# Will this change to a Trainium2 kernel pass its check?

The kernel runs 3 model parts in a row (opt350, modernb, gemma1b) on the 8 cores of one Trainium2 chip. It is written with Tile and Bass and kept as a source tree under src/, which a build step joins into one file. The check builds it, runs it in the instruction-level simulator with the race detector on, and compares the outputs with a reference. The source before the change passes.

## The change

~~~diff
--- a/src/common/lifetimes.py
+++ b/src/common/lifetimes.py
@@ -1,60 +1,60 @@
 STEPS = 281
 LIFE = {
-    "a_gate": (185, 189),
-    "a_h2": (181, 189),
-    "a_hid": (185, 190),
+    "a_gate": (185, 187),
+    "a_h2": (181, 187),
+    "a_hid": (185, 188),
     "a_mix": (0, 181),
-    "a_mixs": (0, 169),
+    "a_mixs": (0, 167),
     "a_n_c": (182, 185),
     "a_n_sq": (183, 185),
     "a_n_var": (184, 185),
-    "a_p": (162, 167),
-    "a_pT": (167, 167),
-    "a_part": (190, 190),
-    "a_parts": (0, 192),
-    "a_q": (155, 162),
-    "a_sm_max": (162, 162),
-    "a_sm_sum": (162, 162),
-    "a_x": (169, 181),
-    "a_x2": (181, 192),
-    "a_yT": (192, 203),
+    "a_p": (161, 165),
+    "a_pT": (165, 165),
+    "a_part": (188, 188),
+    "a_parts": (0, 199),
+    "a_q": (158, 161),
+    "a_sm_max": (161, 161),
+    "a_sm_sum": (161, 161),
+    "a_x": (167, 181),
+    "a_x2": (181, 199),
+    "a_yT": (199, 206),
     "b_gate": (249, 262),
-    "b_h2": (241, 248),
+    "b_h2": (240, 248),
     "b_hall": (0, 262),
     "b_hid": (249, 268),
-    "b_mix": (0, 241),
+    "b_mix": (0, 240),
     "b_mixs": (0, 232),
     "b_n_c": (242, 248),
-    "b_n_sq": (244, 248),
+    "b_n_sq": (245, 248),
     "b_n_var": (246, 248),
     "b_p": (215, 230),
     "b_pT": (217, 232),
     "b_part": (262, 268),
     "b_parts": (0, 272),
-    "b_q": (173, 227),
+    "b_q": (169, 227),
     "b_sm_max": (215, 227),
     "b_sm_sum": (215, 230),
-    "b_x2": (241, 272),
+    "b_x2": (240, 272),
     "b_yT": (272, 274),
-    "causal": (0, 105),
+    "causal": (0, 106),
     "causalT": (0, 113),
     "eps1e-05": (0, 246),
     "eps1e-06": (0, 278),
-    "g_acc": (245, 245),
-    "g_diag": (240, 240),
+    "g_acc": (244, 244),
+    "g_diag": (239, 239),
     "g_f": (276, 279),
-    "g_gains": (197, 237),
+    "g_gains": (195, 237),
     "g_gate": (269, 269),
-    "g_h": (203, 234),
+    "g_h": (206, 234),
     "g_hid": (269, 271),
-    "g_kT": (94, 239),
-    "g_kn": (93, 172),
+    "g_kT": (89, 238),
+    "g_kn": (88, 177),
     "g_last": (276, 281),
-    "g_mixb": (245, 247),
-    "g_mx": (240, 243),
-    "g_n1_sq": (208, 209),
-    "g_n1_t": (211, 211),
-    "g_n1_var": (209, 211),
+    "g_mixb": (244, 247),
+    "g_mx": (239, 241),
+    "g_n1_sq": (207, 211),
+    "g_n1_t": (212, 212),
+    "g_n1_var": (211, 212),
     "g_n2_sq": (250, 252),
     "g_n2_t": (253, 253),
     "g_n2_var": (252, 253),
@@ -64,117 +64,117 @@
     "g_n4_sq": (277, 278),
     "g_n4_t": (279, 279),
     "g_n4_var": (278, 279),
-    "g_ones": (197, 279),
+    "g_ones": (195, 279),
     "g_out": (281, 281),
-    "g_p": (243, 245),
+    "g_p": (241, 244),
     "g_pall": (0, 281),
     "g_part": (271, 271),
     "g_parts": (0, 276),
     "g_pay": (247, 258),
-    "g_qk": (237, 239),
-    "g_qkv": (234, 245),
+    "g_qk": (237, 238),
+    "g_qkv": (234, 244),
     "g_qn": (237, 237),
-    "g_qn_var": (236, 237),
-    "g_qsq": (234, 236),
+    "g_qn_var": (235, 237),
+    "g_qsq": (234, 235),
     "g_rope": (237, 237),
     "g_rows": (281, 281),
-    "g_s": (243, 243),
-    "g_sum": (245, 245),
-    "g_top": (240, 240),
-    "g_top2": (240, 240),
-    "g_v": (174, 245),
+    "g_s": (241, 241),
+    "g_sum": (244, 244),
+    "g_top": (239, 239),
+    "g_top2": (239, 239),
+    "g_v": (179, 244),
     "g_vcols": (0, 237),
-    "g_vrows": (0, 52),
-    "g_wd": (198, 271),
-    "g_wg": (198, 269),
-    "g_wk": (100, 234),
-    "g_wo": (186, 247),
-    "g_wq": (100, 234),
-    "g_wu": (198, 269),
-    "g_wv": (100, 234),
-    "g_x": (203, 255),
+    "g_vrows": (0, 40),
+    "g_wd": (208, 271),
+    "g_wg": (208, 269),
+    "g_wk": (97, 234),
+    "g_wo": (197, 247),
+    "g_wq": (97, 234),
+    "g_wu": (208, 269),
+    "g_wv": (97, 234),
+    "g_x": (206, 255),
     "g_y": (247, 255),
     "ident": (0, 281),
-    "identf": (0, 240),
-    "m_band": (0, 162),
-    "m_cs": (66, 212),
+    "identf": (0, 239),
+    "m_band": (0, 161),
+    "m_cs": (75, 204),
     "m_cs_in": (0, 0),
-    "m_cs_rows": (0, 66),
-    "m_csa": (67, 155),
-    "m_csq": (67, 214),
-    "m_hall0": (0, 205),
-    "m_hall1": (0, 207),
+    "m_cs_rows": (0, 75),
+    "m_csa": (76, 158),
+    "m_csq": (76, 214),
+    "m_hall0": (0, 210),
+    "m_hall1": (0, 213),
     "m_hall2": (0, 214),
-    "m_k": (131, 227),
-    "m_line": (147, 213),
-    "m_ln_c": (123, 200),
-    "m_ln_sq": (124, 200),
-    "m_ln_var": (127, 200),
-    "m_mask0": (67, 216),
-    "m_mask1": (67, 221),
-    "m_mask2": (67, 227),
-    "m_pay": (122, 200),
-    "m_raw": (148, 214),
+    "m_k": (130, 227),
+    "m_line": (141, 205),
+    "m_ln_c": (123, 194),
+    "m_ln_sq": (125, 194),
+    "m_ln_var": (126, 194),
+    "m_mask0": (76, 216),
+    "m_mask1": (76, 221),
+    "m_mask2": (76, 227),
+    "m_pay": (122, 194),
+    "m_raw": (142, 214),
     "m_rows": (274, 274),
     "m_stack": (0, 227),
-    "m_t1": (148, 214),
-    "m_t2": (148, 214),
+    "m_t1": (142, 214),
+    "m_t2": (142, 214),
     "m_turn": (0, 214),
-    "m_v": (131, 232),
+    "m_v": (130, 232),
     "m_vcols": (0, 248),
-    "m_vrows": (0, 51),
-    "m_wd": (74, 268),
-    "m_wg": (74, 262),
-    "m_wk": (68, 210),
-    "m_wo": (74, 241),
-    "m_wq": (68, 214),
-    "m_wu": (74, 262),
-    "m_wv": (68, 213),
-    "m_x": (122, 241),
-    "o_bv": (0, 38),
-    "o_h": (55, 140),
-    "o_hall0": (0, 73),
-    "o_hall1": (0, 98),
-    "o_hall2": (0, 154),
-    "o_hb": (59, 176),
-    "o_hid": (60, 161),
+    "m_vrows": (0, 39),
+    "m_wd": (80, 268),
+    "m_wg": (80, 262),
+    "m_wk": (77, 203),
+    "m_wo": (80, 240),
+    "m_wq": (77, 214),
+    "m_wu": (80, 262),
+    "m_wv": (77, 205),
+    "m_x": (122, 240),
+    "o_bv": (0, 47),
+    "o_h": (38, 136),
+    "o_hall0": (0, 64),
+    "o_hall1": (0, 92),
+    "o_hall2": (0, 147),
+    "o_hb": (46, 166),
+    "o_hid": (48, 153),
     "o_inv": (21, 115),
     "o_k0": (0, 111),
     "o_k1": (0, 113),
-    "o_ln_c": (56, 180),
-    "o_ln_sq": (57, 180),
-    "o_ln_var": (58, 180),
-    "o_max": (9, 105),
-    "o_max2": (87, 110),
-    "o_mix0": (0, 55),
-    "o_mix1": (0, 81),
-    "o_mix2": (0, 126),
+    "o_ln_c": (41, 178),
+    "o_ln_sq": (42, 178),
+    "o_ln_var": (44, 178),
+    "o_max": (9, 106),
+    "o_max2": (99, 110),
+    "o_mix0": (0, 38),
+    "o_mix1": (0, 79),
+    "o_mix2": (0, 124),
     "o_mixs": (8, 115),
     "o_pT": (14, 115),
-    "o_part": (73, 161),
+    "o_part": (64, 153),
     "o_q0": (0, 111),
     "o_q1": (0, 113),
     "o_recv0": (0, 117),
-    "o_recv1": (0, 125),
-    "o_recv2": (0, 176),
-    "o_res": (26, 126),
-    "o_rows": (180, 251),
+    "o_recv1": (0, 129),
+    "o_recv2": (0, 166),
+    "o_res": (26, 124),
+    "o_rows": (178, 251),
     "o_v": (0, 115),
-    "o_vcols": (0, 180),
+    "o_vcols": (0, 178),
     "o_vrows": (0, 5),
-    "o_wdown": (53, 161),
-    "o_wk": (0, 37),
-    "o_wo": (1, 126),
-    "o_wq": (0, 36),
-    "o_wup": (53, 154),
-    "o_wv": (0, 38),
-    "o_xT": (0, 38),
+    "o_wdown": (36, 153),
+    "o_wk": (0, 45),
+    "o_wo": (1, 124),
+    "o_wq": (0, 43),
+    "o_wup": (36, 147),
+    "o_wv": (0, 47),
+    "o_xT": (0, 47),
     "o_xs0": (0, 4),
     "o_xs1": (0, 28),
     "o_xs2": (0, 31),
     "o_yT": (117, 251),
-    "o_z": (55, 177),
+    "o_z": (38, 168),
     "ones": (0, 278),
-    "onesf": (0, 240),
+    "onesf": (0, 239),
 }
 
--- a/src/common/mm.py
+++ b/src/common/mm.py
@@ -1,7 +1,8 @@
 from src.common.kernel import ACT, ALU
 def group(k, out, pairs):
     for i, (lhs, rhs) in enumerate(pairs):
-        k.nc.tensor.matmul(out, lhsT=lhs, rhs=rhs, start=i == 0, stop=i == len(pairs) - 1)
+        last = k.nc.tensor.matmul(out, lhsT=lhs, rhs=rhs, start=i == 0, stop=i == len(pairs) - 1)
+    return last
 def copy(k, out, in_, turn=0):
     if turn % 2 == 0:
         k.nc.vector.tensor_copy(out, in_)
--- a/src/common/order.py
+++ b/src/common/order.py
@@ -1,6 +1,7 @@
 from typing import NamedTuple
 PE, DVE, ACT = 0, 1, 2
 SLACK = 500
+CLOCK = 1.6
 EXCHANGE = 5500
 class Cost(NamedTuple):
     pe: float = 0
@@ -8,7 +9,7 @@
     act: float = 0
     lat: float | None = 0
 def mm(count, n):
-    return count * max(30, n / 2.4 + 4)
+    return 80 + count * max(32, n / CLOCK + 4)
 def vec(n, ops=1):
     return ops * (n + 130) / 0.96
 def act(n, ops=1):
--- a/src/common/stream.py
+++ b/src/common/stream.py
@@ -7,7 +7,7 @@
 ALL = slice(None)
 class Stream:
     def __init__(self, k):
-        self.k, self.tiles, self.turn, self.clock = k, {}, 0, 13000
+        self.k, self.tiles, self.turn, self.clock, self.gates = k, {}, 0, 13000, {}
         self.ring = [k.tc.alloc_semaphore(f"stream{i}") for i in range(RING)]
     def small(self, tile, parts, queue):
         sem = self._next()
@@ -28,12 +28,14 @@
                     after = None
                 for where, src in parts:
                     k.nc.sync.dma_start(out=t[where], in_=src).then_inc(sem, 16)
-    def stage(self, loads):
+    def note(self, name, inst):
+        self.gates.setdefault(name, inst)
+    def stage(self, loads, gate=None):
         size = 0
         for name, shape, parts in loads:
             size += shape[0] * shape[1] * shape[2] * 2 * (shape[3] if len(shape) > 3 else 1)
         yield Cost(lat=0)
-        self.load(loads)
+        self.load(loads, self.gates.get(gate))
         self.clock = max(self.clock, self.k.now()) + size / RATE
         yield Cost(lat=self.clock - self.k.now())
     def __getitem__(self, name):
--- a/src/opt350/ffn.py
+++ b/src/opt350/ffn.py
@@ -10,7 +10,8 @@
     for j in range(c.FT):
         yield Cost(cost(8, c.CH), vec(c.CH) if j % 2 == 0 else 0, act(c.CH) if j % 2 else 0, None if j < c.FT - 1 else 0)
         ps = k.psum(tag, [P, 8, c.OWN])
-        mm.group(k, ps[:], [(w[:, m, j * P : (j + 1) * P], hall[:, :, m, :]) for m in range(c.KT)])
+        first = mm.group(k, ps[:], [(w[:, m, j * P : (j + 1) * P], hall[:, :, m, :]) for m in range(c.KT)])
+        k.stream.note(f"o.ffn{ch}", first)
         mm.add_column(k, hid[:, j, :], ps[:].rearrange("p r a -> p (r a)"), col(k, "opt350_b_up", j), j, relu=True)
     w = k.stream["o_wdown"]
     part = k.sbuf("o_part", [P, 8, c.KT, c.OWN])
--- a/src/opt350/finish.py
+++ b/src/opt350/finish.py
@@ -7,7 +7,7 @@
     nc = k.nc
     yield Cost(cost(8, c.KT * c.OWN), vec(c.KT * c.OWN), 0, 100)
     ps = k.psum(tag, [P, c.KT * c.OWN])
-    mm.group(k, ps[:], [(k.consts.ident[:], s.recv[ch][:, r, :]) for r in range(8)])
+    k.stream.note(f"o.end{ch}", mm.group(k, ps[:], [(k.consts.ident[:], s.recv[ch][:, r, :]) for r in range(8)]))
     z = k.sbuf("o_z", [P, c.KT, c.OWN])
     nc.vector.tensor_tensor(out=z[:].rearrange("p m a -> p (m a)"), in0=ps[:], in1=s.hb[ch][:].rearrange("p m a -> p (m a)"), op=ALU.add)
     y = s.yT[ch] = k.sbuf("o_yT", [P, c.KT, c.OWN])
--- a/src/opt350/project.py
+++ b/src/opt350/project.py
@@ -8,7 +8,8 @@
     yield Cost(cost(64, c.OWN), vec(c.KT * c.OWN), 0, 100)
     ps = k.psum(tag, [P, c.KT, c.OWN])
     for m in range(c.KT):
-        mm.group(k, ps[:, m, :], [(w[:, r, m * P : (m + 1) * P], mix[:, r, :]) for r in range(8)])
+        last = mm.group(k, ps[:, m, :], [(w[:, r, m * P : (m + 1) * P], mix[:, r, :]) for r in range(8)])
+    k.stream.note(f"o.proj{ch}", last)
     z = k.sbuf("o_z", [P, c.KT, c.OWN])
     nc.vector.tensor_tensor(out=z[:], in0=ps[:], in1=s.res[ch][:], op=ALU.add)
     h = s.h[ch] = k.sbuf("o_h", [P, c.KT, c.OWN])
--- a/src/schedule.py
+++ b/src/schedule.py
@@ -42,11 +42,11 @@
     p.add("g.ffn", lambda: g_ffn.run(k, g), ["g.proj", "L.gffn"], tail=20)
     p.add("g.end", lambda: g_fin.run(k, g), ["g.ffn"], tail=8)
 def loads(k, p):
-    def add(name, make, after=(), at=0):
-        p.add("L." + name, lambda: k.stream.stage(make(k.ins)), after, tail=200, at=at)
+    def add(name, make, after=(), gate=None):
+        p.add("L." + name, lambda: k.stream.stage(make(k.ins), gate), [*after, *([gate] if gate else [])], tail=200)
     add("wo", lambda ins: o_plan.late_loads(ins)[:1])
     add("ffn", lambda ins: o_plan.late_loads(ins)[1:], ["L.wo"])
-    add("m1", lambda ins: m_plan.loads(ins)[:3], ["L.ffn"])
+    add("m1", lambda ins: m_plan.loads(ins)[:3], ["L.ffn"], "o.ffn0")
     add("m2", lambda ins: m_plan.loads(ins)[3:], ["L.m1"])
     add("gk", lambda ins: g_plan.cache_loads(ins, "k"), ["L.m2"])
     add("gqkv", g_plan.qkv_loads, ["L.gk"])
~~~

## Review

The diff alters Stream in src/common/stream.py: it adds a gates dictionary, a note method and a gate argument to stage. This look reads the whole file. What does load do with the instruction passed as its second argument, and which semaphores does the ring give to successive loads?

~~~text
$ cat -n src/common/stream.py | sed -n '1,60p'
1	from concourse import mybir
2	from src.common.kernel import BF16
3	from src.common.order import Cost
4	BEHIND = mybir.DependencyInfo(mybir.DependencyClass.Sync, mybir.DependencyReason.DATA)
5	RING = 16
6	RATE = 230
7	ALL = slice(None)
8	class Stream:
9	    def __init__(self, k):
10	        self.k, self.tiles, self.turn, self.clock = k, {}, 0, 13000
11	        self.ring = [k.tc.alloc_semaphore(f"stream{i}") for i in range(RING)]
12	    def small(self, tile, parts, queue):
13	        sem = self._next()
14	        with self.k.tc.tile_critical(name="small", done={(sem, 16 * len(parts)): [tile]}):
15	            for where, src in parts:
16	                queue.dma_start(out=tile[where], in_=src).then_inc(sem, 16)
17	    def _next(self):
18	        self.turn += 1
19	        return self.ring[self.turn % RING]
20	    def load(self, loads, after=None):
21	        k = self.k
22	        for name, shape, parts in loads:
23	            t = self.tiles[name] = k.sbuf(name, shape, BF16)
24	            sem = self._next()
25	            with k.tc.tile_critical(name=f"load_{name}", done={(sem, 16 * len(parts)): [t]}):
26	                if after is not None:
27	                    k.tc.add_manual_dep(k.tc.active_crit_inst, after.ins.name, BEHIND, reason="stream gate")
28	                    after = None
29	                for where, src in parts:
30	                    k.nc.sync.dma_start(out=t[where], in_=src).then_inc(sem, 16)
31	    def stage(self, loads):
32	        size = 0
33	        for name, shape, parts in loads:
34	            size += shape[0] * shape[1] * shape[2] * 2 * (shape[3] if len(shape) > 3 else 1)
35	        yield Cost(lat=0)
36	        self.load(loads)
37	        self.clock = max(self.clock, self.k.now()) + size / RATE
38	        yield Cost(lat=self.clock - self.k.now())
39	    def __getitem__(self, name):
40	        return self.tiles[name]
41	def tiled(ins, name, cols=None, rows=128):
42	    w = ins[name][:, :] if cols is None else ins[name][:, cols]
43	    return w.rearrange("(m p) c -> p m c", p=rows)
44	def cut(ins, name, buf, tiles, cols, width=256):
45	    parts = []
46	    for lo in range(0, cols, width):
47	        c = slice(lo, min(lo + width, cols))
48	        parts.append(((ALL, ALL, c), tiled(ins, name, c)))
49	    return (buf, [128, tiles, cols], parts)
~~~

Line 5 and lines 17 to 30 show that load adds a manual dependency of the first load's critical section on the instruction passed, and takes ring semaphores 16 in rotation by call order. The diff passes gate names in src/schedule.py, so this look reads that file. Which loads and gates follow one another, and do any callers still pass at?

~~~text
$ cat -n src/schedule.py | sed -n '1,80p'
1	from concourse.mybir import EngineType as E
2	from src.common import consts
3	from src.common.order import Schedule
4	from src.gemma1b import attention as g_att, cache as g_cache, config as g_config, ffn as g_ffn, finish as g_fin
5	from src.gemma1b import inputs as g_in, plan as g_plan, project as g_proj, qkv as g_qkv, tables as g_tab
6	from src.modernb import bulk as m_bulk, config as m_config, finish as m_fin, head as m_head, inputs as m_in
7	from src.modernb import keys as m_keys, plan as m_plan, post as m_post, tables as m_tab
8	from src.opt350 import attention as o_att, config as o_config, ffn as o_ffn, finish as o_fin, inputs as o_in
9	from src.opt350 import plan as o_plan, project as o_proj, qkv as o_qkv
10	ENGINES = {E.PE, E.Activation, E.DVE, E.Pool}
11	class State:
12	    def __init__(self):
13	        self.res, self.mixs, self.mix, self.h, self.hb = {}, {}, {}, {}, {}
14	        self.hall, self.recv, self.yT, self.post = {}, {}, {}, {}
15	        self.x2, self.h2, self.hid, self.parts = {}, {}, {}, {}
16	def begin(k, o, m):
17	    k.pid = k.nc.partition_id()
18	    k.stream.load(o_plan.first_loads(k.ins))
19	    consts.build(k)
20	    consts.columns(k, "o_v", o_config.VECTORS, k.nc.scalar)
21	    o_qkv.setup(k, o)
22	    consts.columns(k, "m_v", m_config.VECTORS, k.nc.scalar)
23	    consts.columns(k, "g_v", g_config.VECTORS, k.nc.scalar)
24	    m_tab.start(k, m)
25	def chain(k, p, o, m, g):
26	    p.add("o.in0", lambda: o_in.run(k, o, 0), tail=146, at=3000)
27	    p.add("o.cols", lambda: consts.turn(k, "o_v"), ["o.in0"], tail=143)
28	    p.add("o.qkv0", lambda: o_qkv.run(k, o, 0), ["o.cols"], tail=142, at=6000)
29	    p.add("o.att0", lambda: o_att.run(k, o, 0), ["o.qkv0"], tail=138)
30	    p.add("o.proj0", lambda: o_proj.run(k, o, 0, "c"), ["o.att0", "o.res0", "L.wo"], tail=125)
31	    p.add("o.ffn0", lambda: o_ffn.run(k, o, 0, "c"), ["o.proj0", "L.ffn"], tail=114)
32	    p.add("o.end0", lambda: o_fin.run(k, o, 0, "c"), ["o.ffn0"], tail=100)
33	    p.add("m.in0", lambda: m_in.run(k, m, o.yT[0], 0, "c"), ["o.end0", "m.tab", "m.cols"], tail=95)
34	    p.add("m.keys0", lambda: m_keys.keys(k, m, 0, "c"), ["m.in0", "L.m1"], tail=86)
35	    p.add("m.qa", lambda: m_keys.head_queries(k, m, "c"), ["m.keys0"], tail=80)
36	    p.add("m.head", lambda: m_head.run(k, m, "c"), ["m.qa"], tail=79)
37	    p.add("m.post", lambda: m_post.head(k, m, "c"), ["m.head", "L.m2"], tail=70)
38	    p.add("g.in", lambda: g_in.run(k, g, m.post["a"]), ["m.post", "g.tab"], tail=51)
39	    p.add("g.qkv", lambda: g_qkv.run(k, g), ["g.in", "L.gqkv"], tail=48)
40	    p.add("g.att", lambda: g_att.run(k, g), ["g.qkv", "g.cache", "L.gv"], tail=41)
41	    p.add("g.proj", lambda: g_proj.run(k, g), ["g.att", "L.go"], tail=32)
42	    p.add("g.ffn", lambda: g_ffn.run(k, g), ["g.proj", "L.gffn"], tail=20)
43	    p.add("g.end", lambda: g_fin.run(k, g), ["g.ffn"], tail=8)
44	def loads(k, p):
45	    def add(name, make, after=(), at=0):
46	        p.add("L." + name, lambda: k.stream.stage(make(k.ins)), after, tail=200, at=at)
47	    add("wo", lambda ins: o_plan.late_loads(ins)[:1])
48	    add("ffn", lambda ins: o_plan.late_loads(ins)[1:], ["L.wo"])
49	    add("m1", lambda ins: m_plan.loads(ins)[:3], ["L.ffn"])
50	    add("m2", lambda ins: m_plan.loads(ins)[3:], ["L.m1"])
51	    add("gk", lambda ins: g_plan.cache_loads(ins, "k"), ["L.m2"])
52	    add("gqkv", g_plan.qkv_loads, ["L.gk"])
53	    add("gv", lambda ins: g_plan.cache_loads(ins, "v"), ["L.gqkv", "g.cache"])
54	    add("go", g_plan.out_loads, ["L.gv"])
55	    add("gffn", g_plan.ffn_loads, ["L.go"])
56	def fill(k, p, o, m, g):
57	    for ch in (1, 2):
58	        p.add(f"o.in{ch}", lambda ch=ch: o_in.run(k, o, ch), at=9000 + 2000 * ch, tail=119 - ch)
59	        p.add(f"o.qkv{ch}", lambda ch=ch: o_qkv.run(k, o, ch), [f"o.in{ch}", "o.qkv0"], tail=116 - ch)
60	        p.add(f"o.att{ch}", lambda ch=ch: o_att.run(k, o, ch), [f"o.qkv{ch}", f"o.att{ch - 1}"], tail=112 - ch)
61	        p.add(f"o.proj{ch}", lambda ch=ch: o_proj.run(k, o, ch, "st"), [f"o.att{ch}", f"o.res{ch}", f"o.proj{ch - 1}"], tail=114 - ch)
62	        p.add(f"o.ffn{ch}", lambda ch=ch: o_ffn.run(k, o, ch, "st"), [f"o.proj{ch}", f"o.ffn{ch - 1}"], tail=(113, 88)[ch - 1])
63	        p.add(f"o.end{ch}", lambda ch=ch: o_fin.run(k, o, ch, "st"), [f"o.ffn{ch}", f"o.end{ch - 1}"], tail=74 - ch)
64	        p.add(f"m.in{ch}", lambda ch=ch: m_in.run(k, m, o.yT[ch], ch, "st"), [f"o.end{ch}", "m.in0"], tail=69 - ch)
65	        p.add(f"m.keys{ch}", lambda ch=ch: m_keys.keys(k, m, ch, "st"), [f"m.in{ch}", "m.keys0"], tail=60 - ch)
66	        p.add(f"m.qb{ch}", lambda ch=ch: m_keys.bulk_queries(k, m, ch, "st"), [f"m.keys{ch}", "m.qb0"], tail=55 - ch)
67	    for ch in range(3):
68	        p.add(f"o.res{ch}", lambda ch=ch: o_in.residual(k, o, ch), [f"o.in{ch}", "o.cols"], tail=120)
69	    p.add("m.cols", lambda: consts.turn(k, "m_v"), ["o.qkv0"], tail=110)
70	    p.add("g.cols", lambda: consts.turn(k, "g_v"), ["o.qkv0"], tail=100)
71	    p.add("g.tab", lambda: g_tab.run(k, g), ["g.cols"], tail=60)
72	    p.add("m.tab", lambda: m_tab.run(k, m), ["o.qkv0"], tail=105)
73	    p.add("g.cache", lambda: g_cache.run(k, g), ["L.gk"], tail=62, at=50000)
74	    p.add("m.qb0", lambda: m_keys.bulk_queries(k, m, 0, "st"), ["m.head"], tail=55)
75	    p.add("m.bulk", lambda: m_bulk.run(k, m), ["m.qb1", "m.qb2"], tail=53)
76	    p.add("o.rows", lambda: o_fin.rows(k, o, "s"), ["o.end2"], tail=20)
77	    p.add("o.out", lambda: k.exchange.rows_out("o_out", o_config.PIECE, k.outs[0]), ["o.rows"], tail=12)
78	    p.add("m.proj", lambda: m_post.bulk_project(k, m, "st"), ["m.bulk"], tail=38)
79	    p.add("m.ffn", lambda: m_post.bulk_ffn(k, m, "st"), ["m.proj"], tail=27)
80	    p.add("m.sum", lambda: m_post.bulk_total(k, m, "st"), ["m.ffn"], tail=13)
~~~

Lines 45 to 55 chain the loads, and no add call of lines 47 to 55 passes at; the diff gates only m1, behind job o.ffn0, whose line 31 waits for L.ffn. Schedule is imported from src/common/order.py, whose cost constants the diff also alters. How does Schedule select a job and advance the step number that lifetimes.py counts?

~~~text
$ cat -n src/common/order.py | sed -n '1,80p'
1	from typing import NamedTuple
2	PE, DVE, ACT = 0, 1, 2
3	SLACK = 500
4	EXCHANGE = 5500
5	class Cost(NamedTuple):
6	    pe: float = 0
7	    dve: float = 0
8	    act: float = 0
9	    lat: float | None = 0
10	def mm(count, n):
11	    return count * max(30, n / 2.4 + 4)
12	def vec(n, ops=1):
13	    return ops * (n + 130) / 0.96
14	def act(n, ops=1):
15	    return ops * (n + 220) / 1.2
16	class Stage:
17	    def __init__(self, k, name, make, after, rank):
18	        self.k, self.name, self.make, self.after, self.rank = k, name, make, after, rank
19	        self.steps = self.cost = None
20	        self.ready = self.end = 0
21	        self.done = False
22	    def advance(self):
23	        with self.k.nc.named_scope(self.name):
24	            if self.steps is None:
25	                self.steps = self.make()
26	            self.cost = next(self.steps, None)
27	class Schedule:
28	    def __init__(self, k):
29	        self.k, self.stages, self.free = k, {}, [0.0, 0.0, 0.0]
30	        self.clock = 0.0
31	        k.now = lambda: self.clock
32	    def add(self, name, make, after=(), tail=0, at=0):
33	        s = self.stages[name] = Stage(self.k, name, make, tuple(after), -tail)
34	        s.ready = at
35	    def _begin(self, s, e):
36	        return max(s.ready, self.free[e])
37	    def _starts(self, s):
38	        used = [e for e in (PE, DVE, ACT) if s.cost[e]]
39	        return max([s.ready] + [self.free[e] for e in used[:1]])
40	    def _fits(self, s, others):
41	        for o in others:
42	            for e in (PE, DVE, ACT):
43	                if s.cost[e] and o.cost[e] and self._begin(s, e) + s.cost[e] > self._begin(o, e) + SLACK:
44	                    return False
45	        return True
46	    def _pick(self, open_):
47	        best, before = open_[0], [open_[0]]
48	        for s in open_[1:]:
49	            if self._starts(s) < self._starts(best) and self._fits(s, before):
50	                return s
51	            before.append(s)
52	        return best
53	    def _trace(self, s):
54	        c, begin = s.cost, self._begin(s, PE) if s.cost.pe else s.ready
55	        ends = [begin]
56	        if c.pe:
57	            self.free[PE] = begin + c.pe
58	            ends.append(self.free[PE])
59	        for e in (DVE, ACT):
60	            if c[e]:
61	                first = max(begin + (min(c.pe, 1000) if c.pe else 0), self.free[e])
62	                self.free[e] = first + c[e]
63	                ends.append(self.free[e])
64	        s.end = max([s.end, *ends]) + (c.lat or 0)
65	        s.ready = begin if c.lat is None else s.end
66	        self.clock = begin
67	        s.advance()
68	        if s.cost is None:
69	            s.ready = s.end
70	    def run(self):
71	        waiting, open_ = list(self.stages.values()), []
72	        while waiting or open_:
73	            for s in list(waiting):
74	                if all(self.stages[a].done for a in s.after):
75	                    s.ready = s.end = self.clock = max([s.ready] + [self.stages[a].ready for a in s.after])
76	                    s.advance()
77	                    waiting.remove(s)
78	                    if s.cost is None:
79	                        s.done = True
80	                    else:
~~~

Lines 35 to 67 show that step costs enter the choice of the next step, and line 74 starts a job only once its prerequisites are done; how the step number is counted is not in those lines. LIFE changes in the diff and load allocates through k.sbuf. Where are LIFE, STEPS and the step counter consumed, and where are sbuf and the arena defined?

~~~text
$ grep -rnE 'LIFE|STEPS|lifetimes|arena|Arena|def sbuf|def psum|\.step\b|\.end0|EXCHANGE|\.now\(' src
src/opt350/project.py:4:from src.common.order import EXCHANGE, Cost, mm as cost, vec
src/opt350/project.py:19:    yield Cost(lat=EXCHANGE)
src/opt350/finish.py:4:from src.common.order import EXCHANGE, Cost, act, mm as cost, vec
src/opt350/finish.py:22:    yield Cost(lat=EXCHANGE)
src/opt350/attention.py:3:from src.common.order import EXCHANGE, Cost, act, mm as cost, vec
src/opt350/attention.py:73:    yield Cost(lat=EXCHANGE)
src/opt350/ffn.py:4:from src.common.order import EXCHANGE, Cost, act, mm as cost, vec
src/opt350/ffn.py:25:    yield Cost(lat=EXCHANGE)
src/main.py:4:from src.common.arena import Arena, size_of
src/main.py:22:        k.arena = Arena(pool, banks, buffers)
src/gemma1b/project.py:4:from src.common.order import EXCHANGE, Cost, mm as cost, vec
src/gemma1b/project.py:25:    yield Cost(lat=EXCHANGE)
src/gemma1b/ffn.py:3:from src.common.order import EXCHANGE, Cost, act, mm as cost, vec
src/gemma1b/ffn.py:25:    yield Cost(lat=EXCHANGE)
src/modernb/inputs.py:4:from src.common.order import EXCHANGE, Cost, vec
src/modernb/inputs.py:20:    yield Cost(lat=EXCHANGE)
src/modernb/head.py:3:from src.common.order import EXCHANGE, Cost, act, mm as cost, vec
src/modernb/head.py:32:    yield Cost(lat=EXCHANGE)
src/modernb/bulk.py:3:from src.common.order import EXCHANGE, Cost, act, mm as cost, vec
src/modernb/bulk.py:41:    yield Cost(lat=EXCHANGE)
src/modernb/finish.py:3:from src.common.order import EXCHANGE, Cost, mm as cost, vec
src/modernb/finish.py:10:    yield Cost(lat=EXCHANGE)
src/modernb/post.py:4:from src.common.order import EXCHANGE, Cost, act, mm as cost, vec
src/modernb/post.py:50:    yield Cost(lat=EXCHANGE)
src/modernb/post.py:57:    yield Cost(lat=EXCHANGE)
src/modernb/post.py:69:    yield Cost(lat=EXCHANGE)
src/schedule.py:32:    p.add("o.end0", lambda: o_fin.run(k, o, 0, "c"), ["o.ffn0"], tail=100)
src/schedule.py:33:    p.add("m.in0", lambda: m_in.run(k, m, o.yT[0], 0, "c"), ["o.end0", "m.tab", "m.cols"], tail=95)
src/common/arena.py:3:from src.common.lifetimes import LIFE, STEPS
src/common/arena.py:24:        lo, hi = LIFE.get(name, (0, STEPS))
src/common/arena.py:25:        items.append((name, size, 0, STEPS) if size <= SMALL else (name, size, lo, hi + REST))
src/common/arena.py:39:class Arena:
src/common/arena.py:49:    def sbuf(self, name, shape, dtype):
src/common/arena.py:52:    def psum(self, tag, shape, dtype):
src/common/stream.py:37:        self.clock = max(self.clock, self.k.now()) + size / RATE
src/common/stream.py:38:        yield Cost(lat=self.clock - self.k.now())
src/common/lifetimes.py:1:STEPS = 281
src/common/lifetimes.py:2:LIFE = {
src/common/order.py:4:EXCHANGE = 5500
src/common/kernel.py:9:        self.arena = self.consts = self.stream = self.exchange = None
(51 lines in all)
~~~

The grep answered: LIFE is consumed at lines 24 and 25 of src/common/arena.py, which also defines sbuf, psum and Arena; no step counter was shown beside STEPS. This look follows those lines. How are tiles placed, which memory may two tiles share, and does sharing rest on LIFE or on something the Tile framework tracks?

~~~text
$ cat -n src/common/arena.py | sed -n '1,75p'
1	from random import Random
2	from src.common.kernel import F32
3	from src.common.lifetimes import LIFE, STEPS
4	LIMIT = 207 * 1024
5	ALIGN = 64
6	SMALL = 128
7	REST = 4
8	TRIES = 160
9	BANKS = {"c": 2, "s": 2, "st": 2, "pv": 1, "row": 1}
10	def _pack(items):
11	    placed, where = [], {}
12	    for name, size, lo, hi in items:
13	        spot = 0
14	        for o, e in sorted((o, o + s) for o, s, a, b in placed if a <= hi and lo <= b):
15	            if spot + size <= o:
16	                break
17	            spot = max(spot, e)
18	        placed.append((spot, size, lo, hi))
19	        where[name] = spot
20	    return where, max(o + s for o, s, _, _ in placed)
21	def pack(sizes):
22	    items = []
23	    for name, size in sizes.items():
24	        lo, hi = LIFE.get(name, (0, STEPS))
25	        items.append((name, size, 0, STEPS) if size <= SMALL else (name, size, lo, hi + REST))
26	    noise, best = Random(1), None
27	    for turn in range(TRIES):
28	        key = lambda x: -x[1] * (x[3] - x[2] if turn % 2 else 1) * (1 + turn % 8 * noise.random() / 4)
29	        found = _pack(sorted(items, key=key))
30	        if best is None or found[1] < best[1]:
31	            best = found
32	    assert best[1] <= LIMIT, f"{best[1]} bytes"
33	    return best[0]
34	def size_of(shape, dtype):
35	    size = 4 if dtype == F32 else 2
36	    for n in shape[1:]:
37	        size *= n
38	    return size
39	class Arena:
40	    def __init__(self, sbuf_pool, psum_pool, buffers):
41	        self.pool, self.banks, self.plan = sbuf_pool, psum_pool, buffers
42	        self.place()
43	    def place(self):
44	        self.where = pack({n: -(-self.size(n) // ALIGN) * ALIGN * self.slots(n) for n in self.plan})
45	    def size(self, name):
46	        return self.plan[name][0] if isinstance(self.plan[name], tuple) else self.plan[name]
47	    def slots(self, name):
48	        return self.plan[name][1] if isinstance(self.plan[name], tuple) else 1
49	    def sbuf(self, name, shape, dtype):
50	        assert size_of(shape, dtype) <= self.size(name), f"{name}: {size_of(shape, dtype)} bytes, planned {self.size(name)}"
51	        return self.pool.tile([*shape], dtype, name=name, tag=name, bufs=self.slots(name), offset=self.where[name])
52	    def psum(self, tag, shape, dtype):
53	        return self.banks.tile([*shape], dtype, name=f"ps_{tag}", tag=tag, bufs=BANKS[tag])
~~~

Arena lines 10 to 33 and 49 to 51 answer: a tile gets a fixed offset, and it may overlap tiles whose intervals do not meet its own, where tiles above 128 bytes get 4 added to the last step and smaller ones span all steps; tracking was not shown. Hazards named: overlapped bytes, missing gate waits, ring reuse, sync engine blocking. Which code issues on load's queue, sync, loads with a gate, or builds the pool?

~~~text
$ grep -rnE 'nc\.sync|stream\.(load|small|stage|note)|add_manual_dep|tile_pool|TileContext|tile_critical|BEHIND|wait_ge|then_inc|alloc_semaphore|clear|mm\.group' src
src/opt350/project.py:11:        mm.group(k, ps[:, m, :], [(w[:, r, m * P : (m + 1) * P], mix[:, r, :]) for r in range(8)])
src/opt350/finish.py:10:    mm.group(k, ps[:], [(k.consts.ident[:], s.recv[ch][:, r, :]) for r in range(8)])
src/opt350/attention.py:44:    mm.group(k, s.pv[rows, 0, :], [(s.v[:, b, rows], u.pT[:, b, :]) for b in range(n)])
src/opt350/attention.py:45:    mm.group(k, s.pv[rows, 1, :], [(k.consts.ones[:, 0 : c.HD], u.pT[:, b, :]) for b in range(n)])
src/opt350/ffn.py:13:        mm.group(k, ps[:], [(w[:, m, j * P : (j + 1) * P], hall[:, :, m, :]) for m in range(c.KT)])
src/opt350/ffn.py:22:            mm.group(k, ps[:, i, :], [(w[:, j, cols], hid[:, j, :]) for j in range(c.FT)])
src/opt350/qkv.py:14:    k.stream.small(s.bv, [(slice(0, 1), k.ins["opt350_b_v"][:].unsqueeze(0))], k.nc.scalar)
src/opt350/qkv.py:21:    mm.group(k, ps[:], [(w["o_wq"][:, m, :], s.xT[:, m, cols]) for m in range(c.KT)])
src/opt350/qkv.py:27:    mm.group(k, ps[:], [(w["o_wk"][:, m, :], s.xT[:, m, cols]) for m in range(c.KT)])
src/opt350/qkv.py:36:        mm.group(k, ps[:, i, :], pairs + [(k.consts.ones[0:1, :], s.bv[:])])
src/gemma1b/project.py:11:        mm.group(k, ps[:, m, :], [(w[:, 2 * h + e, m * P : (m + 1) * P], s.mix[:, e, :, h]) for h in range(c.HEADS) for e in range(2)])
src/gemma1b/finish.py:9:    mm.group(k, ps[:], [(k.consts.ident[:], s.parts[:, r, :]) for r in range(8)])
src/gemma1b/finish.py:23:    nc.sync.dma_start(out=k.outs[2][:, :], in_=rows[:].rearrange("p m q -> p (m q)"))
src/gemma1b/attention.py:9:            mm.group(k, past[:, q, b, :], [(s.kT[:, q, e, b, :], s.qk[:, 0:4, e, q]) for e in range(2)])
src/gemma1b/attention.py:10:        mm.group(k, new[:, q, :], [(s.qk[:, 4, e, q : q + 1].broadcast_to([P, P]), s.qk[:, 0:4, e, q]) for e in range(2)])
src/gemma1b/attention.py:53:            mm.group(k, ps[:, e, q, :], [(v[:, q, b, e * P : (e + 1) * P], p[:, q, b, :]) for b in range(c.BT)])
src/gemma1b/ffn.py:12:            mm.group(k, out, [(w[name][:, m, j * P : j * P + n], s.hall[:, :, 2 * m : 2 * m + 2]) for m in range(c.KT)])
src/gemma1b/ffn.py:21:        mm.group(k, ps[:, m, :], [(w["g_wd"][0:n, j, m * P : (m + 1) * P], hid[0:n, j, :]) for j, n in enumerate(c.FTILES)])
src/gemma1b/qkv.py:14:        mm.group(k, ps[:, i, :], [(w[name][:, m, j * P : (j + 1) * P], s.h[:, m, own]) for m in range(c.KT)])
src/gemma1b/qkv.py:22:    mm.group(k, total[:], [(k.consts.ones[:], sq[:, :, e, :]) for e in range(2)])
src/modernb/tables.py:12:    k.stream.small(s.cs_in, parts, nc.scalar)
src/modernb/bulk.py:31:        mm.group(k, out[x * 64 : x * 64 + 64], pairs)
src/modernb/post.py:12:        mm.group(k, ps[:, m, :], [(w[0:r, j, i, cols], mix(r, j, i)) for j in range(4) for i, r in enumerate((128, 64))])
src/modernb/post.py:26:            mm.group(k, ps[:], [(w[buf][:, m, cols], h(m)) for m in range(c.KT)])
src/modernb/post.py:33:    mm.group(k, out, pairs)
src/modernb/post.py:36:    mm.group(k, ps[:], [(k.consts.ident[:], s.parts[name][:, r, :]) for r in range(8)])
src/modernb/keys.py:29:        mm.group(k, ps[:, i], [(w["m_wk"][:, m, cols], hall[:, :, m].rearrange("p r g a -> p g r a")) for m in range(c.KT)])
src/modernb/keys.py:35:    mm.group(k, ps[:], [(flat[:, m, :], w["m_wv"][:, m, :]) for m in range(c.KT)])
src/modernb/keys.py:43:        mm.group(k, ps[:, i], [(k.stream["m_wq"][:, m, cols], hall[:, 0:4, m, 0, :]) for m in range(c.KT)])
src/modernb/keys.py:54:        mm.group(k, ps[:, i], [(k.stream["m_wq"][:, m, cols], hall[:, :, m, bass.ds(s.half, 1), :].rearrange("p r g a -> p (r g) a")) for m in range(c.KT)])
src/schedule.py:18:    k.stream.load(o_plan.first_loads(k.ins))
src/schedule.py:46:        p.add("L." + name, lambda: k.stream.stage(make(k.ins)), after, tail=200, at=at)
src/common/stream.py:4:BEHIND = mybir.DependencyInfo(mybir.DependencyClass.Sync, mybir.DependencyReason.DATA)
src/common/stream.py:11:        self.ring = [k.tc.alloc_semaphore(f"stream{i}") for i in range(RING)]
src/common/stream.py:14:        with self.k.tc.tile_critical(name="small", done={(sem, 16 * len(parts)): [tile]}):
src/common/stream.py:16:                queue.dma_start(out=tile[where], in_=src).then_inc(sem, 16)
src/common/stream.py:25:            with k.tc.tile_critical(name=f"load_{name}", done={(sem, 16 * len(parts)): [t]}):
src/common/stream.py:27:                    k.tc.add_manual_dep(k.tc.active_crit_inst, after.ins.name, BEHIND, reason="stream gate")
src/common/stream.py:30:                    k.nc.sync.dma_start(out=t[where], in_=src).then_inc(sem, 16)
src/common/consts.py:48:    k.stream.small(rows, parts, queue)
(41 lines in all)
~~~

No other nc.sync site in src appeared beyond stream.py line 30 and gemma1b/finish.py line 23, the pool builder was not matched, and no wait_ge is among the printed lines; stream.small has three src call sites. The critical section of stream.py lines 25 to 30 decides gate and ring. Where does the library treat done, manual dependencies and explicit tile offsets?

~~~text
$ grep -rnE 'def tile_critical|def add_manual_dep|active_crit_inst|def tile\(|overlap|\bdone\b.*(sem|crit)|def _crit|critical.*(deadlock|cycle|priority)|offset: int|def tile_pool' lib/concourse
(library or docs, not printed)
~~~

The grep pointed to lib/concourse/tile_rust.pyi, with tile_critical at line 849, add_manual_dep at 675 and tile offset at 128. Open hazards remain: LIFE overlap, gate reversal, ring semaphore reuse, and the sync order. This look reads around line 849: what does a critical section wait for, and how does done treat a semaphore used again?

~~~text
$ cat -n lib/concourse/tile_rust.pyi | sed -n '846,925p'
(library or docs, not printed)
~~~

The stub lines gave signatures and did not show how waits or done counts work, so every hazard stays open. The docs pages on Tile may state it for critical sections, manual dependencies and explicit offsets. Which pages and lines describe done, semaphores reused by critical sections, tiles at overlapping offsets, and manual dependencies?

~~~text
$ grep -rnE 'done=|\bdone\b.*semaphore|tile_critical|add_manual_dep|offset=|manual dep|share bytes|same bytes|program order|priority' docs
(library or docs, not printed)
~~~

The grep pointed to docs/trainium-docs/programming-models/02-tile.md: line 48 makes an explicit-offset tile's first write wait for earlier users of its bytes; line 62 warns of one cyclic case; line 110 says scheduling may reorder. This look reads there. What governs a semaphore shared by sections, and what governs instruction order?

~~~text
$ cat -n docs/trainium-docs/programming-models/02-tile.md | sed -n '108,182p'
(library or docs, not printed)
~~~

Lines 147 to 161 answer that done counts start at section entry and, on a listed semaphore, a section's increment waits for the previous section's count, increments from other cores aside (line 174); line 110 lets the default scheduler reorder but keeps dependencies. A new hazard follows from the changed costs: jobs interleave differently on tags such as o_ln_c and m_raw. How many slots do they have, where are they allocated, and is a manual schedule used?

~~~text
$ grep -rnE 'manual_schedule|issue_after|_ln|ln_c|_var\b|"o_z|"o_h"|"o_part|"m_raw|"m_line|"m_t1|"m_pay|"o_hid|_sq"|"o_yT|"o_hb|"o_res"' src
src/opt350/inputs.py:16:    r = k.sbuf("o_res", [P, c.KT, c.OWN])
src/opt350/project.py:12:    z = k.sbuf("o_z", [P, c.KT, c.OWN])
src/opt350/project.py:14:    h = s.h[ch] = k.sbuf("o_h", [P, c.KT, c.OWN])
src/opt350/project.py:15:    yield from norms.norm(k, "o_ln", z[:], h[:], c.KT, c.OWN, c.D, c.EPS, col(k, "opt350_g_a", 0, c.KT), col(k, "opt350_b_a", 0, c.KT), tag)
src/opt350/project.py:17:    hb = s.hb[ch] = k.sbuf("o_hb", [P, c.KT, c.OWN])
src/opt350/plan.py:19:    "o_res": (OWN, 3),
src/opt350/plan.py:30:    "o_z": (OWN, 2),
src/opt350/plan.py:31:    "o_ln_c": (OWN, 2),
src/opt350/plan.py:32:    "o_ln_sq": (OWN, 2),
src/opt350/plan.py:33:    "o_ln_var": (c.OWN * 4, 2),
src/opt350/plan.py:34:    "o_h": (OWN, 3),
src/opt350/plan.py:35:    "o_hb": (OWN, 3),
src/opt350/plan.py:36:    "o_hid": c.FT * c.CH * 2,
src/opt350/plan.py:37:    "o_part": c.KT * c.CH * 2,
src/opt350/plan.py:38:    "o_yT": (OWN, 3),
src/opt350/finish.py:11:    z = k.sbuf("o_z", [P, c.KT, c.OWN])
src/opt350/finish.py:13:    y = s.yT[ch] = k.sbuf("o_yT", [P, c.KT, c.OWN])
src/opt350/finish.py:14:    yield from norms.norm(k, "o_ln", z[:], y[:], c.KT, c.OWN, c.D, c.EPS, col(k, "opt350_g_m", 0, c.KT), col(k, "opt350_b_m", 0, c.KT), tag)
src/opt350/ffn.py:9:    hid = k.sbuf("o_hid", [P, c.FT, c.CH])
src/opt350/ffn.py:16:    part = k.sbuf("o_part", [P, 8, c.KT, c.OWN])
src/gemma1b/plan.py:26:    "g_qn_var": 40,
src/gemma1b/plan.py:50:    BUFFERS |= {_name + "_sq": _n * 2, _name + "_var": 64, _name + "_t": _n * 4}
src/modernb/inputs.py:14:    pay = k.sbuf("m_pay", [P, n + (c.KT * 4 if ch == 0 else 0)])
src/modernb/inputs.py:18:    yield from norms.norm(k, "m_ln", x, h, c.KT, c.OWN, c.D, c.EPS, col(k, "modernb_g_a", 0, c.KT), tag=tag)
src/modernb/plan.py:28:    "m_ln_c": (OWN, 2),
src/modernb/plan.py:29:    "m_ln_sq": (OWN, 2),
src/modernb/plan.py:30:    "m_ln_var": (c.OWN * 4, 2),
src/modernb/plan.py:31:    "m_pay": (OWN + 48, 2),
src/modernb/plan.py:32:    "m_line": (c.KT * 256, 2),
src/modernb/plan.py:33:    "m_raw": (512, 2),
src/modernb/plan.py:34:    "m_t1": 1024,
src/modernb/plan.py:54:    for _name in ("x2", "h2", "n_c", "n_sq", "yT"):
src/modernb/plan.py:58:    BUFFERS[f"{_p}_n_var"] = _n * 4
src/modernb/keys.py:9:    raw = k.sbuf("m_raw", [P, 2, n])
src/modernb/keys.py:11:    t1, t2 = k.sbuf("m_t1", [P, 2, n], F32), k.sbuf("m_t2", [P, 2, n], F32)
src/modernb/keys.py:23:    line = k.sbuf("m_line", [P, c.KT, 2, 8, c.PIECE])
src/schedule.py:85:    with k.tc.manual_schedule(engines=ENGINES):
src/common/lifetimes.py:9:    "a_n_sq": (183, 185),
src/common/lifetimes.py:10:    "a_n_var": (184, 185),
src/common/lifetimes.py:28:    "b_n_sq": (244, 248),
(70 lines in all)
~~~

The grep answered: o_ln_c, o_z, m_raw and m_ln_c have two slots, m_t1 one; the printed lines allocate o_z, m_raw and m_t1 and only pass the prefixes o_ln and m_ln to norms.norm, and schedule.py line 85 sets a manual schedule for ENGINES. The gate becomes active through stream.py line 27, and the earlier library grep put add_manual_dep at tile_rust.pyi line 675. Which argument waits, and what types are accepted?

~~~text
$ cat -n lib/concourse/tile_rust.pyi | sed -n '640,715p'
(library or docs, not printed)
~~~

The stub lines 671 to 682 answer that a Sync dependency holds from_inst back until the instruction named by the string to_name is finished, except in some cases: both sides on the PE array, a to_name that is a send given local_sem= or a then_inc DMA of GpSimd, or a side that stands for a block(), branch or loop; for a section without done=, a later instruction that reads its output on every path is to be named. None of these fits a sync-queue section with done= behind a matmul, so stream.py line 27 makes the first load's section wait for the matmul. Nothing fires in the lines read; packed size, remote transfers and the exact step numbers were not opened. Does the check agree that the changed kernel passes?

## Verdict

1. The change gates the first m1 load behind an o.ffn0 matmul, alters the matmul cost and alters many LIFE entries, so order and addresses change.
2. Gate: schedule.py line 31 puts o.ffn0 behind L.ffn, and the new prerequisite puts L.m1 behind o.ffn0. The gate is recorded before use. As none of the exceptions in stub lines 671 to 682 fits, the first load's section waits for the matmul, so stream.py line 27 has the right direction. No reverse wait was seen.
3. Ring: load order in schedule.py lines 47 to 55 is kept. For semaphores listed in done= and incremented from this core, page 02-tile.md line 157 makes an increment wait for the previous section's count, which closes the reuse of sixteen semaphores.
4. Overlap: arena.py lines 14 to 25 separate intervals, with 4 added to the last step of tiles above 128 bytes; 02-tile.md line 48 adds waits for earlier users of the bytes. The LIFE bounds were compared at a few entries: new bounds coincide at o_hall0 and o_part (64), o_recv2 and o_hb (166), a_x2 and a_yT (199). This was sampled, not replayed, so it stays partly open.
5. Slots: o_z and o_ln_c have two; psum depth and norm steps were not replayed. Open, likely harmless.
6. Memory: arena.py line 32 refuses above the limit. g_wo, g_wd, g_wg and g_wu start later, while g_wq, g_wk and g_wv start at 97 instead of 100; sizes were not summed. Open.
7. Remote transfers were not read. The risk that weighs most is a stale LIFE interval; the sampled entries agree, so the kernel likely passes.

Forecast: passes.

## The check

~~~text
tile_stack_opt350_modernb_gemma1b.py: 40 modules, 1719 lines
Relative error of output 0 in the simulator: 6.195e-03
Relative error of output 1 in the simulator: 8.964e-03
Relative error of output 2 in the simulator: 1.198e-02
1 passed
~~~

## What the pass rests on

The check answered: the kernel passed, and src now holds the changed lifetimes. The choice weighed most is the separation of LIFE intervals at arena.py line 14, since fixed offsets then decide who shares bytes. From the docs grep, line 48 of 02-tile.md states the overlap rule. What happens when a tile is written on another tile's bytes?

~~~text
$ cat -n docs/trainium-docs/programming-models/02-tile.md | sed -n '44,68p'
(library or docs, not printed)
~~~

This look is on LIFE intervals for weights of the modernb stage, where the m1 gate delays the loads. The ffn weights m_wd, m_wg and m_wu have long intervals in the diff. Which source lines load and read them, and what sizes does the plan give them?

~~~text
$ grep -rnE 'm_w[dgu]|"m_wo"|"g_kn"|g_kT|"o_w(up|down|q|k|v)"|"o_xT"' src
src/opt350/plan.py:9:    "o_wq": c.KT * 256,
src/opt350/plan.py:10:    "o_wk": c.KT * 256,
src/opt350/plan.py:11:    "o_wv": c.KT * 256,
src/opt350/plan.py:13:    "o_wup": c.KT * c.FT * 256,
src/opt350/plan.py:14:    "o_wdown": c.FT * c.D * 2,
src/opt350/plan.py:18:    "o_xT": c.KT * c.T * 2,
src/opt350/plan.py:53:    return [x_tiles(ins, 0), of("w_q", "o_wq"), of("w_k", "o_wk"), of("w_v", "o_wv"), x_tiles(ins, 1), x_tiles(ins, 2)]
src/opt350/plan.py:57:        cut(ins, "opt350_w_up", "o_wup", c.KT, c.FT * 128),
src/opt350/plan.py:58:        cut(ins, "opt350_w_down", "o_wdown", c.FT, c.D),
src/opt350/ffn.py:7:    w = k.stream["o_wup"]
src/opt350/ffn.py:16:    w = k.stream["o_wdown"]
src/opt350/qkv.py:7:    s.xT = k.sbuf("o_xT", [P, c.KT, c.T])
src/opt350/qkv.py:21:    mm.group(k, ps[:], [(w["o_wq"][:, m, :], s.xT[:, m, cols]) for m in range(c.KT)])
src/opt350/qkv.py:27:    mm.group(k, ps[:], [(w["o_wk"][:, m, :], s.xT[:, m, cols]) for m in range(c.KT)])
src/opt350/qkv.py:35:        pairs = [(s.xT[:, m, t * P : (t + 1) * P], w["o_wv"][:, m, :]) for m in range(c.KT)]
src/gemma1b/config.py:17:VECTORS = [("g_a", KT), ("g_a2", KT), ("g_m", KT), ("g_m2", KT), ("g_qn", 2), ("g_kn", 2), ("cos", 1), ("sin", 1)]
src/gemma1b/plan.py:10:    "g_kn": CACHE,
src/gemma1b/plan.py:11:    "g_kT": CACHE,
src/gemma1b/plan.py:61:    return [({"k": "g_kn", "v": "g_v"}[which], [128, c.OWN, c.BT, c.HD], parts)]
src/gemma1b/cache.py:6:    kn = k.stream["g_kn"]
src/gemma1b/cache.py:7:    s.kT = k.sbuf("g_kT", [P, c.OWN, 2, c.BT, P])
src/modernb/plan.py:12:    "m_wo": 8 * c.D * 2,
src/modernb/plan.py:13:    "m_wg": c.KT * c.FC * 2,
src/modernb/plan.py:14:    "m_wu": c.KT * c.FC * 2,
src/modernb/plan.py:15:    "m_wd": 2 * c.D * 2,
src/modernb/plan.py:84:        ("m_wo", [128, 4, 2, c.D], wo),
src/modernb/plan.py:85:        cut(ins, "modernb_w_gate", "m_wg", c.KT, c.FC),
src/modernb/plan.py:86:        cut(ins, "modernb_w_up", "m_wu", c.KT, c.FC),
src/modernb/plan.py:87:        ("m_wd", [128, 2, c.D], wd),
src/modernb/post.py:7:    w = k.stream["m_wo"]
src/modernb/post.py:25:        for ps, buf in ((gate, "m_wg"), (up, "m_wu")):
src/modernb/post.py:32:    pairs = [(k.stream["m_wd"][0:r, i, m * P : (m + 1) * P], s.hid[name][0:r, i]) for i, r in enumerate(c.FTILES)]
src/common/lifetimes.py:50:    "g_kT": (89, 238),
src/common/lifetimes.py:51:    "g_kn": (88, 177),
src/common/lifetimes.py:126:    "m_wd": (80, 268),
src/common/lifetimes.py:127:    "m_wg": (80, 262),
src/common/lifetimes.py:129:    "m_wo": (80, 240),
src/common/lifetimes.py:131:    "m_wu": (80, 262),
src/common/lifetimes.py:165:    "o_wdown": (36, 153),
src/common/lifetimes.py:166:    "o_wk": (0, 45),
(44 lines in all)
~~~

The two looks answered: page 02-tile.md line 48 makes a first write wait for the last use of tiles written earlier on those bytes, and m_wo is planned at modernb/plan.py line 12 and fetched in post.py line 7. Its LIFE interval is (80, 240). Does cutting that interval stop the kernel?

The choice weighed most is that each LIFE interval reaches the last use in emission order. m_wo is loaded at step 80 and its interval runs to 240. With (80, 81), arena.py lines 14 and 25 let tiles that begin at step 86 or later take its bytes. Their first write must then wait for the last read of m_wo, and where such a tile is needed earlier in the fixed engine order, that wait can never end. The build should report a deadlock.

~~~diff
--- a/src/common/lifetimes.py
+++ b/src/common/lifetimes.py
@@ -126,7 +126,7 @@
     "m_wd": (80, 268),
     "m_wg": (80, 262),
     "m_wk": (77, 203),
-    "m_wo": (80, 240),
+    "m_wo": (80, 81),
     "m_wq": (77, 214),
     "m_wu": (80, 262),
     "m_wv": (77, 205),
~~~

Deadlock, likely found by Tile's scheduler at the build: a tile placed on the bytes of m_wo waits for a read that stands behind that tile's own users in the fixed order.

~~~text
tile_stack_opt350_modernb_gemma1b.py: 40 modules, 1719 lines
E   concourse.bass_interp.DeadlockException: Deadlock detected!
E   Tile g_kT_1161 (needed by I-1690, InstTensorCopy from src/common/mm.py:10) is waiting for a slot of tag 'g_kT' (without tag= or offset=, a tile's tag is its name) of pool 'sbuf' (bufs=1); live tiles on the bytes of that tag's free slots: m_wo_1067.
E   If tiles on the same bytes must be live at the same time, give one of them other bytes, for example with offset= or a larger ring window.
Core 0 deadlocked waiting for tile slot g_kT_1161 (space=SB, bytes=2228224, tag=Some("g_kT_sbuf_95")) in I-1690
Core 0 deadlocked waiting for tile slot g_kT_1161 (space=SB, bytes=2228224, tag=Some("g_kT_sbuf_95")) in I-1681
(cores stuck: [0]; every core's waits and its program are in check.log)
1 failed
~~~

## Why

In the changed src/common/lifetimes.py, m_wo spans (80, 240) and g_kT (89, 238). Lines 14 and 25 of src/common/arena.py keep these meeting intervals on separate bytes, and the check passed. With m_wo cut to (80, 81), its end plus REST is 85, below 89, and the build stopped in Tile's scheduler: g_kT waited for a slot while m_wo was live on those bytes. By 02-tile.md line 48, a tile placed by offset has its first write wait for the last use of tiles written earlier there. The run bears out this one interval; the other intervals, the o.ffn0 gate and the ring semaphores were not broken separately.

To carry away: with m_wo kept until 241 before the change and 240 after it the kernel passed, while an end at 81 put g_kT on m_wo's live bytes and the build deadlocked.

Read before the verdict: src/common/stream.py:1-60, src/schedule.py:1-80, src/common/order.py:1-80, src/common/arena.py:1-75, lib/concourse/tile_rust.pyi:846-925, docs/trainium-docs/programming-models/02-tile.md:108-182, lib/concourse/tile_rust.pyi:640-715.
